# Will this change to a Trainium2 kernel pass its check?

The kernel runs 3 model parts in a row (siglip, confl, internlm) on the 8 cores of one Trainium2 chip. It is written with Tile and Bass and kept as a source tree under src/, which a build step joins into one file. The check builds it, runs it in the instruction-level simulator with the race detector on, and compares the outputs with a reference. The source before the change passes.

## The change

~~~diff
--- a/src/common/exchange.py
+++ b/src/common/exchange.py
@@ -3,7 +3,6 @@
     return nc.gpsimd.remote_dma_broadcast_einops(out, src, remote_sem=sem, local_sem=s.sent, repeat="R p f -> S p R f")
 def scatter(nc, s, out, src, sem):
     return nc.gpsimd.remote_dma_broadcast_einops(out, src, remote_sem=sem, local_sem=s.sent, rearrange="R (S i) u f -> S (R i) u f")
-def credit(nc, s, sem, *bufs):
-    i = nc.gpsimd.remote_sem_update_broadcast(sem, s.sent, release=list(bufs))
-    assert i.ins.remote_sem_inc() == ARRIVE, i.ins.remote_sem_inc()
+def prepare(nc, s):
+    nc.gpsimd.remote_sem_update_broadcast(s.hello, s.sent, release=[])
 
--- a/src/common/sems.py
+++ b/src/common/sems.py
@@ -1,12 +1,12 @@
 LOCAL = """zero up_pe up_act dn_pe dn_act dn_dve at_s at_m at_e at_r at_p at_t
-at_c at_v at_x con_pool con_dve col_act fin fin1 fin2 fin3 pw_in
+at_c at_v at_x con_pool con_dve col_dve fin fin1 fin2 fin3 pw_in
 vec_in1 vec_in2 vec_in3 qk_pe qk_dve qk_act v_pe
 v_act v_dve res_pe h1_act h1_dve vec_in cst_dve vec_pe vec_dve rot_pe rot_dve
 rot_act tab_pe tab_dve norm_in row_in glu_pe glu_act glu_dve cv_pe cv_dve cv_tr
-cv_act sent norm_in2 kt_pe kt_act il_pe il_dve il_act il_sq fold_dve il_fold
+cv_act sent kt_pe kt_act il_pe il_dve il_act il_sq fold_dve il_fold
 fold_pe fold_w fold_k hand_pe y_dve""".split()
 HALVES = ["own_pe", "own_dve", "own_act", "res_in"]
-REMOTE = ["gat0", "gat1", "sct00", "sct01", "sct10", "sct11", "conv", "yout0", "yout1", "yout2", "last", "free"]
+REMOTE = ["gat0", "gat1", "sct00", "sct01", "sct10", "sct11", "conv", "yout0", "yout1", "yout2", "last", "free", "hello"]
 class Sems:
     def __init__(self, tc):
         for n in LOCAL:
--- a/src/confl/plan.py
+++ b/src/confl/plan.py
@@ -39,12 +39,12 @@
 def norm_rows(nc, s, ins, rows):
     for i, n in enumerate(NORM):
         for j in range(2):
-            nc.gpsimd.dma_start(out=rows[2 * i + j, :], in_=ins["confl_" + ("g_", "b_")[j] + n]).then_inc(s.row_in, 16)
+            nc.sync.dma_start(out=rows[2 * i + j, :], in_=ins["confl_" + ("g_", "b_")[j] + n]).then_inc(s.row_in, 16)
 def norms(nc, a, s, rows):
     nc.sync.wait_ge(s.row_in, 160)
     for g in range(4):
         src = rows[:, 256 * g : 256 * g + 256].unsqueeze(0).broadcast_to([32, 10, 256])
-        nc.sync.dma_start(out=a["normL"][32 * g : 32 * g + 32, :, :], in_=src).then_inc(s.norm_in2, 16)
+        nc.sync.dma_start(out=a["normL"][32 * g : 32 * g + 32, :, :], in_=src).then_inc(s.norm_in, 16)
 def load_last(nc, a, stream, ins, which):
     name, k = ("f2up", 8) if which == F2UP else ("f2down", 4)
     stream.load(nc.sync, which, a[f"cw_{name}"][:, :, :], rows(ins[f"confl_w_{name}"], k))
--- a/src/confl/tables.py
+++ b/src/confl/tables.py
@@ -32,5 +32,5 @@
 def loaded(nc, s, stream):
     for i, _ in plan.ROW.values():
         nc.tensor.wait_ge(*stream.at(i))
-    nc.vector.wait_ge(s.norm_in2, 64)
+    nc.vector.wait_ge(s.norm_in, 192)
 
--- a/src/prologue.py
+++ b/src/prologue.py
@@ -1,4 +1,4 @@
-from src.common import consts, vectors
+from src.common import consts, exchange, vectors
 from src.common.exchange import ARRIVE
 from src.confl import plan as cplan
 from src.internlm import plan as iplan
@@ -11,7 +11,7 @@
     vectors.load(nc.sync, vs, a["rowS"], s.vec_in, slice(splan.FIRST))
     splan.load(nc, a, stream, ins)
     consts.make(nc, a, s)
-    qkv.clear(nc, a, s)
+    exchange.prepare(nc, s)
     cplan.vectors(vc, vt, ins)
     iplan.vectors(vc, vt, ins)
     cplan.vectors_pid(vc, ins, pid)
@@ -22,15 +22,15 @@
     nc.tensor.wait_ge(s.con_dve, 1)
     ps = a.f32(7, vs.w)
     vectors.columns(nc, a, vs, a["rowS"], ps, (s.vec_in, 16 * splan.FIRST), s.vec_pe, slice(0, 18))
-    nc.scalar.wait_ge(s.vec_pe, 1)
-    nc.scalar.copy(a["biasA"][:, :], ps[:, 0:9])
-    nc.scalar.copy(a["gainA"][:, :], ps[:, 9:18]).then_inc(s.col_act, 1)
+    nc.vector.wait_ge(s.vec_pe, 1)
+    nc.vector.tensor_copy(a["biasA"][:, :], ps[:, 0:9])
+    nc.vector.tensor_copy(a["gainA"][:, :], ps[:, 9:18]).then_inc(s.col_dve, 1)
     return pid
 def weights(nc, a, s, stream, ins, rows):
-    splan.load_rows(nc, a, s, stream, ins)
     cplan.norm_rows(nc, s, ins, rows)
     nc.sync.wait_ge(s.gat[1], ARRIVE)
     splan.load_rest(nc, a, s, stream, ins)
+    splan.load_rows(nc, a, s, stream, ins)
     cplan.load(nc, a, stream, ins)
     cplan.norms(nc, a, s, rows)
 def later(nc, a, s, stream, ins):
@@ -64,7 +64,7 @@
     iplan.values(nc, a, stream, ins, 6, 8)
 def columns(nc, a, s, vs, vt, vc):
     ps = a.f32(7, vs.w)
-    nc.tensor.wait_ge(s.col_act, 1)
+    nc.tensor.wait_ge(s.col_dve, 1)
     vectors.columns(nc, a, vs, a["rowS"], ps, (s.vec_in1, 16 * (len(vs.loads) - splan.FIRST)), s.vec_pe, slice(18, None))
     vectors.keep(nc, ps, a["vecS"][:, 0 : vs.w], (s.vec_pe, 2), s.vec_dve)
     for i, (vec, row, sem, out) in enumerate(((vt, "rowT", s.vec_in3, "taps"), (vc, "rowC", s.vec_in2, "vecC"))):
--- a/src/schedule.py
+++ b/src/schedule.py
@@ -175,7 +175,7 @@
         nc.scalar.wait_ge(s.yout2, 16 * 4)
         nc.scalar.wait_ge(s.il_dve, 13)
         nc.scalar.nop().then_inc(s.fin3, 1)
-        nc.gpsimd.wait_ge(s.sent, 16 * (24 + 14 + 16 + 4 + 4))
+        nc.gpsimd.wait_ge(s.sent, 16 * (1 + 24 + 14 + 16 + 4 + 4))
         nc.gpsimd.wait_ge(s.last, 16 * 4)
         nc.gpsimd.nop().then_inc(s.fin2, 1)
     for i in (0, 2, 1):
--- a/src/siglip/plan.py
+++ b/src/siglip/plan.py
@@ -15,13 +15,13 @@
 def load(nc, a, stream, ins):
     g = lambda n: ins[f"siglip_{n}"]
     for i, n in enumerate(("w_q", "w_k", "w_v")):
-        stream.load(nc.sync, WQ + i, a["sw_qkv"][:, i, :, :], rows(g(n), 9))
+        stream.load(nc.scalar, WQ + i, a["sw_qkv"][:, i, :, :], rows(g(n), 9))
 def load_rows(nc, a, s, stream, ins):
     g = lambda n: ins[f"siglip_{n}"]
     for i, n in ((BO, "b_o"), (BD, "b_down")):
         stream.load(nc.sync, i, a["brow"][:, i - BO, :], g(n).rearrange("(g w) -> g w", g=4))
     for i, n in enumerate(("g_m", "b_m")):
-        spread(nc.gpsimd, a["normS"][:, i, :], g(n), s.norm_in)
+        spread(nc.sync, a["normS"][:, i, :], g(n), s.norm_in)
 def load_rest(nc, a, s, stream, ins):
     g = lambda n: ins[f"siglip_{n}"]
     put = lambda i, out, in_: stream.load(nc.sync, i, out, in_)
--- a/src/siglip/qkv.py
+++ b/src/siglip/qkv.py
@@ -7,14 +7,13 @@
 ACT = mybir.ActivationFunctionType
 BANKS = (4, 7, 5, 6)
 def clear(nc, a, s):
-    nc.gpsimd.wait_ge(s.con_pool, 1)
     for n in ("sw_o", "qT", "kT", "mixT"):
         x = nc.gpsimd.memset(a[n][64:128, :, :], 0.0)
     x.then_inc(s.zero, 1)
 FOLD = 3
 def fold(nc, a, s, stream, part):
     t, w, ps, bias = nc.tensor, a["sw_qkv"], a.f32(FOLD, 6), a["biasA"]
-    t.wait_ge(s.col_act, 1)
+    t.wait_ge(s.col_dve, 1)
     t.wait_ge(*stream.at(plan.WQ + part))
     for hd in range(HEADS):
         out = ps[0:DH, 2 * part + hd : 2 * part + hd + 1]
@@ -22,12 +21,11 @@
             x = t.matmul(out, w[:, part, c, hd * DH : hd * DH + DH], bias[:, c : c + 1], start=c == 0, stop=c == K - 1, skip_group_check=True)
     part == 2 and x.then_inc(s.fold_pe, 1)
 def scale(nc, a, s, stream, i):
-    nc.vector.wait_ge(s.col_act, 1)
     nc.vector.wait_ge(*stream.at(plan.WQ + i))
     gain = a["gainA"][:, :].unsqueeze(2).broadcast_to([128, K, QKV])
     nc.vector.tensor_tensor(a["sg_qkv"][:, i, :, :], a["sw_qkv"][:, i, :, :], gain, ALU.mult).then_inc(s.fold_w, 1)
 def scale_k(nc, a, s, stream):
-    nc.scalar.wait_ge(s.col_act, 1)
+    nc.scalar.wait_ge(s.col_dve, 1)
     nc.scalar.wait_ge(*stream.at(plan.WK))
     for c in range(K):
         x = nc.scalar.activation(a["sg_qkv"][:, 1, c, :], a["sw_qkv"][:, 1, c, :], ACT.Copy, scale=a["gainA"][:, c : c + 1])
--- a/src/siglip/start.py
+++ b/src/siglip/start.py
@@ -11,6 +11,7 @@
         entry.settle(nc, a, s, h)
         own.launch(nc, a, s, h, -1, W, h == 0)
         qkv.scale(nc, a, s, stream, 2 * h)
+    qkv.clear(nc, a, s)
     qkv.scale_k(nc, a, s, stream)
     for part in range(3):
         qkv.fold(nc, a, s, stream, part)
~~~

## Review

The change moves loads between queues, replaces the credit helper by a hello broadcast, and moves column copies from scalar to vector. Question: where in src are norm_in, norm_in2, row_in, col_act, zero, sent, free, credit and fin2 used?

~~~text
$ grep -rnE 'norm_in|row_in|col_act|s\.zero|s\.sent|s\.free|hello|credit|con_pool|fin2|normS|normL' src
src/prologue.py:27:    nc.scalar.copy(a["gainA"][:, :], ps[:, 9:18]).then_inc(s.col_act, 1)
src/prologue.py:67:    nc.tensor.wait_ge(s.col_act, 1)
src/schedule.py:162:    done = {(s.fin, 1): [full[0][:, :]], (s.fin1, 1): [full[2][:, :]], (s.fin3, 1): [full[1][:, :]], (s.fin2, 1): a.listed(None, range(8)) + [norms[:, :]]}
src/schedule.py:178:        nc.gpsimd.wait_ge(s.sent, 16 * (24 + 14 + 16 + 4 + 4))
src/schedule.py:180:        nc.gpsimd.nop().then_inc(s.fin2, 1)
src/internlm/mix.py:34:    sem, rounds = ((s.sct[1][0], 7), (s.sct[1][1], 7), (s.conv, 2), (s.free, 1))[n]
src/common/outputs.py:6:        nc.gpsimd.remote_dma_broadcast_einops(out, part, remote_sem=sem, local_sem=s.sent, repeat="R u i w -> S R u i w")
src/common/outputs.py:9:    nc.gpsimd.remote_dma_broadcast_einops(every, part, remote_sem=sem, local_sem=s.sent, repeat="R q i w -> S (R i) q w")
src/common/consts.py:9:    p.affine_select(ident[:, :], ident[:, :], [[-1, 128]], ALU.is_equal, 0.0, base=0, channel_multiplier=1).then_inc(s.con_pool, 1)
src/common/consts.py:12:    v.wait_ge(s.con_pool, 1)
src/common/plan.py:44:    yield chain(86272, 94464, ("normS", BF, 128, 2, 288), ("normL", BF, 128, 10, 256))
src/common/exchange.py:3:    return nc.gpsimd.remote_dma_broadcast_einops(out, src, remote_sem=sem, local_sem=s.sent, repeat="R p f -> S p R f")
src/common/exchange.py:5:    return nc.gpsimd.remote_dma_broadcast_einops(out, src, remote_sem=sem, local_sem=s.sent, rearrange="R (S i) u f -> S (R i) u f")
src/common/exchange.py:6:def credit(nc, s, sem, *bufs):
src/common/exchange.py:7:    i = nc.gpsimd.remote_sem_update_broadcast(sem, s.sent, release=list(bufs))
src/common/sems.py:2:at_c at_v at_x con_pool con_dve col_act fin fin1 fin2 fin3 pw_in
src/common/sems.py:5:rot_act tab_pe tab_dve norm_in row_in glu_pe glu_act glu_dve cv_pe cv_dve cv_tr
src/common/sems.py:6:cv_act sent norm_in2 kt_pe kt_act il_pe il_dve il_act il_sq fold_dve il_fold
src/confl/chain.py:24:    return a["normL"][:, 2 * n, :], a["normL"][:, 2 * n + 1, :]
src/confl/tables.py:35:    nc.vector.wait_ge(s.norm_in2, 64)
src/confl/plan.py:42:            nc.gpsimd.dma_start(out=rows[2 * i + j, :], in_=ins["confl_" + ("g_", "b_")[j] + n]).then_inc(s.row_in, 16)
src/confl/plan.py:44:    nc.sync.wait_ge(s.row_in, 160)
src/confl/plan.py:47:        nc.sync.dma_start(out=a["normL"][32 * g : 32 * g + 32, :, :], in_=src).then_inc(s.norm_in2, 16)
src/siglip/chain.py:9:    own.normalize(nc, a, s, h, 0, W, EPS, a["normS"][:, 0, :], a["normS"][:, 1, :])
src/siglip/attn.py:13:    nc.vector.wait_ge(s.norm_in, 128)
src/siglip/plan.py:24:        spread(nc.gpsimd, a["normS"][:, i, :], g(n), s.norm_in)
src/siglip/plan.py:31:    nc.sync.wait_ge(s.zero, 1)
src/siglip/qkv.py:10:    nc.gpsimd.wait_ge(s.con_pool, 1)
src/siglip/qkv.py:13:    x.then_inc(s.zero, 1)
src/siglip/qkv.py:17:    t.wait_ge(s.col_act, 1)
src/siglip/qkv.py:25:    nc.vector.wait_ge(s.col_act, 1)
src/siglip/qkv.py:30:    nc.scalar.wait_ge(s.col_act, 1)
src/siglip/qkv.py:53:        eng.wait_ge(s.zero, 1)
~~~

The grep listed one wait on norm_in (src/siglip/attn.py line 13, 128) and one on norm_in2. Question: in which order does src/schedule.py call sattn.run and tables.loaded?

~~~text
$ cat -n src/schedule.py | sed -n '1,80p'
1	from concourse import mybir
2	from src import prologue
3	from src.common import outputs, own, plan, vectors
4	from src.common.arena import Arena
5	from src.common.sems import Sems
6	from src.common.stream import Stream
7	from src.common.warm import table, warm
8	from src.confl import attn, chain, conv, ff, tables
9	from src.confl import plan as cplan
10	from src.confl import qkv as cqkv
11	from src.internlm import keys, mix, scores, spread
12	from src.internlm import qkv as iqkv
13	from src.siglip import attn as sattn
14	from src.siglip import chain as schain
15	from src.siglip import ff as sff
16	from src.siglip import start
17	ACT = mybir.ActivationFunctionType
18	BF = mybir.dt.bfloat16
19	def blocks(nc, a, s, stream, ins, pid, vs, vc, vt, full):
20	    S, C = (lambda n: a["vecS"][:, vs.col[n] :]), (lambda n: a["vecC"][:, vc.col[n] :])
21	    C1 = lambda n: C(n)[:, 0:1]
22	    key = lambda c: keys.chunk(nc, a, s, stream, c, (4, 7))
23	    got = lambda h, k, factor, seeded=False: chain.collect(nc, a, s, h, k, factor, seeded)
24	    take = lambda h: chain.handover(nc, a, s, h, 1, 288)
25	    go = lambda h, k, n: chain.settle(nc, a, s, h, k, n)
26	    out = lambda h, k: own.launch(nc, a, s, h, k, 256)
27	    keep = lambda h, k: own.save(nc, a, s, h, k, 256)
28	    sattn.run(nc, a, s, stream)
29	    table(nc, a, ACT.Gelu_apprx_tanh, 0)
30	    warm(nc, a, 5, 4)
31	    schain.settle(nc, a, s, 0)
32	    own.launch(nc, a, s, 0, 0, 288)
33	    cplan.load_gated(nc, a, s, ins, pid)
34	    schain.collect(nc, a, s, 1)
35	    warm(nc, a, 4, 4)
36	    schain.settle(nc, a, s, 1)
37	    own.launch(nc, a, s, 1, 0, 288)
38	    warm(nc, a, 7, 4)
39	    up_bias = a["vecS"][:, vs.col["b_up"] : vs.col["b_up"] + 4], S("b_up_t")
40	    sff.up(nc, a, s, stream, 0, up_bias, {})
41	    tables.loaded(nc, s, stream)
42	    tables.expand(nc, a, s, stream, a["taps"])
43	    cqkv.clear(nc, a, s)
44	    sff.down(nc, a, s, stream, 0, {})
45	    sff.up(nc, a, s, stream, 1, up_bias, {3: lambda: take(0), 4: lambda: go(0, 1, 0)})
46	    sff.down(nc, a, s, stream, 1, {1: lambda: out(0, 1)})
47	    table(nc, a, ACT.Silu, 1)
48	    tables.turn(nc, a, s)
49	    warm(nc, a, 3, 4)
50	    up1 = lambda h, hooks: ff.up(nc, a, s, stream, h, "f1", 10 + 4 * h, 3, C("b_f1up"), cplan.F1UP, hooks)
51	    down1 = lambda h, hooks: ff.down(nc, a, s, stream, h, "f1", 10 + 4 * h, (24 + 4 * h, 16 + 4 * h, 8), cplan.F1DOWN, hooks)
52	    up1(0, {2: lambda: take(1), 3: lambda: go(1, 1, 0)})
53	    down1(0, {0: lambda: out(1, 1)})
54	    nc.tensor.wait_ge(s.tab_dve, 3)
55	    key(0)
56	    nc.tensor.wait_ge(s.up_act, 14)
57	    warm(nc, a, 4, 0)
58	    up1(1, {2: lambda: got(0, 2, 0.5), 3: lambda: go(0, 2, 1)})
59	    own.launch(nc, a, s, 0, 2, 256, False)
60	    down1(1, {})
61	    own.seed(nc, a, s, 1, 2, 256)
62	    nc.tensor.wait_ge(s.kt_act, 2)
63	    warm(nc, a, 5, 4)
64	    cqkv.project(nc, a, s, stream, 0, 4, (24, 8), C1, {0: lambda: got(1, 2, 0.5, True), 1: lambda: go(1, 2, 1)})
65	    out(1, 2)
66	    cqkv.rotate(nc, a, s, 0)
67	    warm(nc, a, 12, 5)
68	    cqkv.project(nc, a, s, stream, 1, 4, (24, 8), C1)
69	    table(nc, a, ACT.Exp, 2)
70	    cqkv.rotate(nc, a, s, 1)
71	    keep(1, 2)
72	    for h in range(2):
73	        outputs.send(nc, s, full[0], a[f"y0_{h}"][:, :], h, s.yout0)
74	    attn.run(nc, a, s, stream, 8, 4, (32, 24, 8), 3)
75	    table(nc, a, ACT.Sigmoid, 3)
76	    go(0, 3, 2)
77	    out(0, 3)
78	    key(1)
79	    keep(0, 3)
80	    got(1, 3, 1.0, True)
~~~

The blocks list showed tables.loaded at line 41 after sattn.run at line 28. Question: which loads does src/siglip/plan.py put on each queue?

~~~text
$ cat -n src/siglip/plan.py | sed -n '1,50p'
1	from src.common.vectors import spread
2	from src.siglip.config import DH
3	WQ, WK, WV, BO, BD, UP, DOWN, DOWN_T, WO = range(9)
4	FIRST = 2
5	def vectors(vec, ins):
6	    g = lambda n: ins[f"siglip_{n}"]
7	    for n in ("b_a", "g_a"):
8	        vec.add(n, g(n), 9)
9	    for n in ("b_q", "b_k", "b_v"):
10	        vec.add(n, g(n), 1, 2)
11	    vec.add("b_up", g("b_up")[0:512], 4)
12	    vec.add("b_up_t", g("b_up")[512:538])
13	def rows(w, k):
14	    return w.rearrange("(p c) n -> p c n", c=k)
15	def load(nc, a, stream, ins):
16	    g = lambda n: ins[f"siglip_{n}"]
17	    for i, n in enumerate(("w_q", "w_k", "w_v")):
18	        stream.load(nc.sync, WQ + i, a["sw_qkv"][:, i, :, :], rows(g(n), 9))
19	def load_rows(nc, a, s, stream, ins):
20	    g = lambda n: ins[f"siglip_{n}"]
21	    for i, n in ((BO, "b_o"), (BD, "b_down")):
22	        stream.load(nc.sync, i, a["brow"][:, i - BO, :], g(n).rearrange("(g w) -> g w", g=4))
23	    for i, n in enumerate(("g_m", "b_m")):
24	        spread(nc.gpsimd, a["normS"][:, i, :], g(n), s.norm_in)
25	def load_rest(nc, a, s, stream, ins):
26	    g = lambda n: ins[f"siglip_{n}"]
27	    put = lambda i, out, in_: stream.load(nc.sync, i, out, in_)
28	    put(UP, a["sw_up"][:, :, :], rows(g("w_up"), 9))
29	    put(DOWN, a["sw_down"][:, 0:4, :], rows(g("w_down")[0:512, :], 4))
30	    put(DOWN_T, a["sw_down"][0:26, 4, :], g("w_down")[512:538, :])
31	    nc.sync.wait_ge(s.zero, 1)
32	    put(WO, a["sw_o"][0:DH, :, :], g("w_o").rearrange("(h p) n -> p h n", p=DH))
~~~

The change moves clear into src/siglip/start.py, whose body was not printed in the earlier results. Question: which vector and scalar work stands ahead of the new place of clear?

~~~text
$ cat -n src/siglip/start.py | sed -n '1,40p'
1	from src.common import own
2	from src.common.warm import warm
3	from src.siglip import entry, qkv
4	from src.siglip.config import W
5	def run(nc, a, s, stream, cols, finish):
6	    for h in range(2):
7	        entry.statistics(nc, a, s, h)
8	    for h in range(2):
9	        own.average(nc, a, s, h, -1)
10	    for h in range(2):
11	        entry.settle(nc, a, s, h)
12	        own.launch(nc, a, s, h, -1, W, h == 0)
13	        qkv.scale(nc, a, s, stream, 2 * h)
14	    qkv.scale_k(nc, a, s, stream)
15	    for part in range(3):
16	        qkv.fold(nc, a, s, stream, part)
17	    finish()
18	    entry.residual(nc, a)
19	    qkv.biases(nc, a, s, cols)
20	    warm(nc, a, 4, 2)
21	    for h in range(2):
22	        qkv.keys(nc, a, s, h)
23	        qkv.order(nc, a, s, h)
24	    qkv.keep(nc, a, s)
25	    qkv.values(nc, a, s)
~~~

Question: does src/common/stream.py give one semaphore per load, or counts shared by several loads or queues?

~~~text
$ cat -n src/common/stream.py | sed -n '1,60p'
1	RING = 16
2	class Stream:
3	    def __init__(self, tc):
4	        self.ring, self.place = [tc.alloc_semaphore(f"load{i}") for i in range(RING)], {}
5	    def at(self, key):
6	        i = self.place[key]
7	        return self.ring[i % RING], 16 * (i // RING + 1)
8	    def load(self, eng, key, out, in_):
9	        assert key not in self.place, key
10	        i = self.place[key] = len(self.place)
11	        if i >= RING:
12	            eng.wait_ge(self.ring[i % RING], 16 * (i // RING))
13	        eng.dma_start(out=out, in_=in_).then_inc(self.ring[i % RING], 16)
~~~

The plan of siglip showed two spread calls raising norm_in; their number of transfers remains unseen. Question: how many increments does each spread in src/common/vectors.py make?

~~~text
$ cat -n src/common/vectors.py | sed -n '1,60p'
1	class Vectors:
2	    def __init__(self):
3	        self.n, self.w, self.col, self.loads, self.cuts = 0, 0, {}, [], []
4	    def add(self, name, ap, k=1, blocks=1, starts=(0,)):
5	        n = ap.shape[0]
6	        self.col[name] = self.w
7	        self.loads.append((self.n, n, ap))
8	        for b in range(blocks):
9	            m = n // blocks
10	            for c in range(k):
11	                self.cuts += [(self.w, self.n + b * m + c, m // k, k, p) for p in starts]
12	                self.w += 1
13	        self.n += n
14	def load(eng, vec, row, sem, part=slice(None)):
15	    for lo, n, ap in vec.loads[part]:
16	        eng.dma_start(out=row[:, lo : lo + n], in_=ap.rearrange("(r n) -> r n", r=1)).then_inc(sem, 16)
17	def columns(nc, a, vec, row, ps, loaded, sem, part=slice(None)):
18	    t, one = nc.tensor, a["ident"][0:1, 0:1]
19	    if not part.start:
20	        t.matmul(ps, a["ident"][:, :], a["sel"][:, 0, 16:17].broadcast_to([128, vec.w]), start=True, stop=True, skip_group_check=True)
21	    t.wait_ge(*loaded)
22	    for w, lo, n, k, p in vec.cuts[part]:
23	        x = t.matmul(ps[p : p + n, w : w + 1], row[:, lo : lo + (n - 1) * k + 1 : k], one, start=True, stop=True, skip_group_check=True)
24	    x.then_inc(sem, 1)
25	def keep(nc, ps, out, ready, sem):
26	    nc.vector.wait_ge(*ready)
27	    nc.vector.tensor_copy(out, ps).then_inc(sem, 1)
28	def spread(eng, out, ap, sem):
29	    W = out.shape[1]
30	    for g in range(4):
31	        row = ap[g * W : g * W + W].rearrange("(r w) -> r w", r=1)
32	        eng.dma_start(out=out[32 * g : 32 * g + 32, :], in_=row.broadcast_to([32, W])).then_inc(sem, 16)
~~~

Lines 1 to 80 of src/schedule.py showed the blocks, not yet the calls of first and weights. Question: in which order does run() call first, start, weights and blocks?

~~~text
$ cat -n src/schedule.py | sed -n '160,200p'
160	    full = [nc.dram_tensor(f"full{i}", list(o.shape), BF) for i, o in enumerate(rows)]
161	    norms = nc.dram_tensor("norms", [10, 1024], BF)
162	    done = {(s.fin, 1): [full[0][:, :]], (s.fin1, 1): [full[2][:, :]], (s.fin3, 1): [full[1][:, :]], (s.fin2, 1): a.listed(None, range(8)) + [norms[:, :]]}
163	    with tc.tile_critical(name="layers", done=done):
164	        pid = prologue.first(nc, a, s, stream, ins, vs, vc, vt)
165	        start.run(nc, a, s, stream, a["vecS"][:, vs.col["b_q"] :], lambda: prologue.columns(nc, a, s, vs, vt, vc))
166	        prologue.weights(nc, a, s, stream, ins, norms[:, :])
167	        prologue.later(nc, a, s, stream, ins)
168	        blocks(nc, a, s, stream, ins, pid, vs, vc, vt, full)
169	        tail(nc, a, s, full)
170	        mix.values(nc, a, s, stream)
171	        mix.project(nc, a, s, stream)
172	        nc.gpsimd.wait_ge(s.y_dve, 4)
173	        outputs.send(nc, s, full[1], a["y1_0"][:, :], 0, s.yout2)
174	        mix.collect(nc, a, s)
175	        nc.scalar.wait_ge(s.yout2, 16 * 4)
176	        nc.scalar.wait_ge(s.il_dve, 13)
177	        nc.scalar.nop().then_inc(s.fin3, 1)
178	        nc.gpsimd.wait_ge(s.sent, 16 * (24 + 14 + 16 + 4 + 4))
179	        nc.gpsimd.wait_ge(s.last, 16 * 4)
180	        nc.gpsimd.nop().then_inc(s.fin2, 1)
181	    for i in (0, 2, 1):
182	        outputs.store(nc.sync, rows[i], full[i])
183	    nc.sync.dma_start(out=outs[2][:, :], in_=a["y2all"][:, :, :].rearrange("p q w -> p (q w)"))
~~~

The grep showed attn.py line 13 waiting for 128 on norm_in, which the change would let 12 transfers reach. Question: what does src/siglip/attn.py have the vector engine and others do before line 13?

~~~text
$ cat -n src/siglip/attn.py | sed -n '1,60p'
1	from src.common import attention, mlp
2	from src.siglip import chain, plan
3	from src.siglip.config import D, DH
4	def run(nc, a, s, stream):
5	    q = lambda hd, t: a["qT"][:, hd, t * 128 : t * 128 + 128]
6	    k = lambda hd: a["kT"][:, hd, :]
7	    v = lambda c, hd: a["V"][:, c, hd * DH : hd * DH + DH]
8	    mix = lambda hd, h: a["mixT"][0:DH, hd, h * 256 : h * 256 + 256]
9	    for sem in (s.qk_dve, s.qk_act, s.v_act, s.v_dve):
10	        nc.tensor.wait_ge(sem, 2)
11	    for load in (plan.BO, plan.BD):
12	        nc.tensor.wait_ge(*stream.at(load))
13	    nc.vector.wait_ge(s.norm_in, 128)
14	    half0 = project(nc, a, s, stream, 0)
15	    attention.run(nc, a, s, 0, q, k, v, mix, lambda hd: a["qkvb"][0:DH, 4 + hd : 5 + hd], DH, 0, 5, {8: half0[0:3], 9: half0[3:6]})
16	    mlp.down(project(nc, a, s, stream, 1), {})
17	    chain.collect(nc, a, s, 0)
18	def project(nc, a, s, stream, h):
19	    lhs = lambda m, u: a["mixT"][:, m, h * 256 + u * 128 : h * 256 + u * 128 + 128]
20	    ready = [(s.at_x, 2 * h + 1), (s.at_x, 2 * h + 2)]
21	    return mlp.steps(nc, a, s, h, (6 * h, 2 * h, 4 * h), D, lhs, [128, 128], a["sw_o"], ready, stream.at(plan.WO), (1, 2, 4, 5))
~~~

Question: does cplan.load in src/confl/plan.py make sync wait for anything behind attn.py line 13 before norms adds to norm_in?

~~~text
$ cat -n src/confl/plan.py | sed -n '1,72p'
1	from concourse import bass
2	from src.confl.config import TAPS
3	(F1UP, F1DOWN, WQ, WK, WV, WO, COS, SIN, B_F1, B_O, PW2, B_PW2, B_F2, F2UP, F2DOWN) = range(20, 35)
4	PIDS = 2
5	ROW = {"b_f1down": (B_F1, 4), "b_o": (B_O, 5), "b_pw2": (B_PW2, 6), "b_f2down": (B_F2, 7)}
6	NORM = ("f1", "a", "c", "f2", "out")
7	def vectors(vec, row, ins):
8	    g = lambda n: ins[f"confl_{n}"]
9	    for n in ("b_f1up", "b_f2up"):
10	        vec.add(n, g(n), 4)
11	    for n in ("b_q", "b_k", "b_v", "g_dw", "b_dw"):
12	        vec.add(n, g(n))
13	    row.add("taps", g("taps").rearrange("j c -> (j c)"), 1, TAPS)
14	def vectors_pid(vec, ins, pid):
15	    for i, n in enumerate(("b_u", "b_gate")):
16	        vec.add(n, ins["confl_b_pw1"][bass.ds(pid * 128 + 1024 * i, 128)])
17	def rows(w, k):
18	    return w.rearrange("(p c) n -> p c n", c=k)
19	def load(nc, a, stream, ins):
20	    g = lambda n: ins[f"confl_{n}"]
21	    put = lambda i, out, in_: stream.load(nc.sync, i, out, in_)
22	    row = lambda n: put(ROW[n][0], a["brow"][:, ROW[n][1], 0:256], g(n).rearrange("(g w) -> g w", g=4))
23	    put(F1UP, a["cw_f1up"][:, :, :], rows(g("w_f1up"), 8))
24	    put(F1DOWN, a["cw_f1down"][:, :, :], rows(g("w_f1down"), 4))
25	    for i, n in enumerate("qkv"):
26	        put(WQ + i, a["cw_qkv"][:, i, :, :], rows(g(f"w_{n}"), 8))
27	    put(WO, a["cw_o"][:, :, :], rows(g("w_o"), 1))
28	    for i, n in enumerate(("cos", "sin")):
29	        put(COS + i, a["cs"][:, i, :, :], g(n).rearrange("(p t) e -> p t e", t=4))
30	    row("b_f1down")
31	    row("b_o")
32	    put(PW2, a["cw_pw2"][:, :, :], rows(g("w_pw2"), 1))
33	    row("b_pw2")
34	    row("b_f2down")
35	def load_gated(nc, a, s, ins, pid):
36	    for i in range(2):
37	        src = rows(ins["confl_w_pw1"], 8)[:, :, bass.ds(pid * 128 + 1024 * i, 128)]
38	        nc.scalar.dma_start(out=a["cw_pw1"][:, i, :, :], in_=src).then_inc(s.pw_in, 16)
39	def norm_rows(nc, s, ins, rows):
40	    for i, n in enumerate(NORM):
41	        for j in range(2):
42	            nc.gpsimd.dma_start(out=rows[2 * i + j, :], in_=ins["confl_" + ("g_", "b_")[j] + n]).then_inc(s.row_in, 16)
43	def norms(nc, a, s, rows):
44	    nc.sync.wait_ge(s.row_in, 160)
45	    for g in range(4):
46	        src = rows[:, 256 * g : 256 * g + 256].unsqueeze(0).broadcast_to([32, 10, 256])
47	        nc.sync.dma_start(out=a["normL"][32 * g : 32 * g + 32, :, :], in_=src).then_inc(s.norm_in2, 16)
48	def load_last(nc, a, stream, ins, which):
49	    name, k = ("f2up", 8) if which == F2UP else ("f2down", 4)
50	    stream.load(nc.sync, which, a[f"cw_{name}"][:, :, :], rows(ins[f"confl_w_{name}"], k))
~~~

norms makes sync wait for row_in alone; stream waits in cplan.load reach ring places 0 to 5, loads ahead of normS. Question: what do docs say of increments of several DMAs that share one semaphore?

~~~text
$ grep -rnE 'SemaphoreRace|[Ss]emaphore race|partial(ly)? (wait|count|increment)|intermediate (value|count|threshold)|concurrent increment|unordered increment|increments? (from|of) (two|different|several)|ambiguous' docs
(library or docs, not printed)
~~~

The docs grep pointed to docs/trainium-docs/engines/05-dma-engines.md line 152, on two transfers in flight with one semaphore. Question: what does that passage say of a wait below the total, as at attn.py line 13 with 128 of 192?

~~~text
$ cat -n docs/trainium-docs/engines/05-dma-engines.md | sed -n '148,158p'
(library or docs, not printed)
~~~

start.py lines 6 to 13 showed statistics, average, settle, launch and scale ahead of the new clear. Question: does src/siglip/entry.py drain the vector engine in settle, between the new vector write of gainA and the read in scale?

~~~text
$ cat -n src/siglip/entry.py | sed -n '1,60p'
1	from concourse import bass, mybir
2	from src.common import own
3	from src.siglip.config import EPS, W
4	ALU = mybir.AluOpType
5	def load(nc, a, s, ins, pid):
6	    for t in range(4):
7	        src = ins["siglip_x"][bass.ds(pid * 16 + 128 * t, 16), :]
8	        nc.scalar.dma_start(out=a["x64"][16 * t : 16 * t + 16, :], in_=src).then_inc(s.res_in[t // 2], 16)
9	def statistics(nc, a, s, h):
10	    r = slice(32 * h, 32 * h + 32)
11	    nc.tensor.wait_ge(s.res_in[h], 32)
12	    for g in range(4):
13	        i = nc.tensor.matmul(a.f32(h, W)[32 * g : 32 * g + 32, :], a["ident"][r, r], a["x64"][r, W * g : W * g + W], start=True, stop=True, skip_group_check=True)
14	    i.then_inc(s.res_pe, 1)
15	    nc.vector.wait_ge(s.res_pe, h + 1)
16	    own.rows(nc, a, s, h, a.f32(h, W))
17	def settle(nc, a, s, h):
18	    v = nc.vector
19	    mean, r = own.moments(nc, a, s, h, -1, EPS)
20	    v.drain()
21	    v.tensor_scalar(a[f"xn{h}"][:, :], a.f32(h, W), mean, r, ALU.subtract, ALU.mult)
22	    own.turn(nc, a, s, h, W)
23	def residual(nc, a):
24	    for h in range(2):
25	        nc.vector.tensor_copy(a["xown"][:, h, 0:W], a.f32(h, W))
~~~

The DMA page says that, with one semaphore for two transfers that overlap in time, early completions of the second can make up the count waited for on the first. Question: does the check report the shared norm_in?

## Verdict

1. The change puts normS (src/siglip/plan.py line 24) and normL (src/confl/plan.py line 47) on sync and on one semaphore, norm_in. Before, norm_in had 2 x 4 x 16 = 128, the full count for attn.py line 13, and norm_in2 had 4 x 16 = 64.
2. Now the total is 192, but attn.py line 13 still waits for 128. Sync does not wait for normS before norms: row_in counts other loads, issued earlier, and the stream waits in cplan.load (ring places 0 to 5) concern loads ahead of normS. Nothing read makes sync wait for vector to pass line 13. One queue does not help: early normL increments can fill 128 while part of normS is in flight. This likely fires, and weighs most. tables.loaded at 192 takes the full total.
3. gainA: settle drains vector (entry.py line 20) between the copy and scale; scalar and tensor wait on col_dve. Closed.
4. norms rows: row_in at 160 is the full count. Closed.
5. hello: sent gains a term of 16; the amount added and the unwaited remote signal remain open, likely harmless.

Forecast: semaphore race.

## The check

~~~text
tile_stack_siglip_confl_internlm.py: 41 modules, 1490 lines
E   concourse.bass_interp.WorkerRaceCondition: Worker process crashed during simulation: 1 (exit code 1), 2 (exit code 1), 3 (exit code 1), 4 (exit code 1), 5 (exit code 1), 6 (exit code 1), 7 (exit code 1), 8 (exit code 1)
E   Worker 1 raised bass_rust.SemaphoreRace: SP (I-708) increments semaphore 145:norm_in from 128 to 144 and is not ordered after DVE (I-776)'s wait for it >= 128, which can be met by SP (I-680) (incremented it to 16), SP (I-681) (incremented it to 32), SP (I-682) (incremented it to 48), SP (I-683) (incremented it to 64), SP (I-684) (incremented it to 80), SP (I-685) (incremented it to 96), SP (I-686) (incremented it to 112), SP (I-687) (incremented it to 128) and also by SP (I-681) (incremented it to 32), SP (I-682) (incremented it to 48), SP (I-683) (incremented it to 64), SP (I-684) (incremented it to 80), SP (I-685) (incremented it to 96), SP (I-686) (incremented it to 112), SP (I-687) (incremented it to 128) and this update: on hardware the wait may pass after either.
E   (The other workers' errors are in this exception's `raised`, and on stderr.)
1 failed
~~~

## Finding the cause

The result confirmed the shared norm_in: SP I-708 raises it from 128 to 144 without being ordered after the wait of DVE I-776 for 128. Question: does a separate semaphore for the normL transfers, with the full count of 64 in tables.loaded, remove the report and show any further one?

I-680 to I-687 are the eight normS transfers, 2 x 4 x 16 = 128 in total (spread, called in src/siglip/plan.py). I-708 is the first of the four normL transfers in norms, src/confl/plan.py line 47. The wait is src/siglip/attn.py line 13. Sync issues I-708 without waiting for vector to pass that wait, so its completions can stand in for those of a normS transfer still in flight, and normS could be read early. The change set this off by replacing norm_in2 with norm_in in src/confl/plan.py line 47, with the total of 192 in src/confl/tables.py line 35.

~~~diff
--- a/src/common/sems.py
+++ b/src/common/sems.py
@@ -3,7 +3,7 @@
 vec_in1 vec_in2 vec_in3 qk_pe qk_dve qk_act v_pe
 v_act v_dve res_pe h1_act h1_dve vec_in cst_dve vec_pe vec_dve rot_pe rot_dve
 rot_act tab_pe tab_dve norm_in row_in glu_pe glu_act glu_dve cv_pe cv_dve cv_tr
-cv_act sent kt_pe kt_act il_pe il_dve il_act il_sq fold_dve il_fold
+cv_act sent norm_in2 kt_pe kt_act il_pe il_dve il_act il_sq fold_dve il_fold
 fold_pe fold_w fold_k hand_pe y_dve""".split()
 HALVES = ["own_pe", "own_dve", "own_act", "res_in"]
 REMOTE = ["gat0", "gat1", "sct00", "sct01", "sct10", "sct11", "conv", "yout0", "yout1", "yout2", "last", "free", "hello"]
--- a/src/confl/plan.py
+++ b/src/confl/plan.py
@@ -44,7 +44,7 @@
     nc.sync.wait_ge(s.row_in, 160)
     for g in range(4):
         src = rows[:, 256 * g : 256 * g + 256].unsqueeze(0).broadcast_to([32, 10, 256])
-        nc.sync.dma_start(out=a["normL"][32 * g : 32 * g + 32, :, :], in_=src).then_inc(s.norm_in, 16)
+        nc.sync.dma_start(out=a["normL"][32 * g : 32 * g + 32, :, :], in_=src).then_inc(s.norm_in2, 16)
 def load_last(nc, a, stream, ins, which):
     name, k = ("f2up", 8) if which == F2UP else ("f2down", 4)
     stream.load(nc.sync, which, a[f"cw_{name}"][:, :, :], rows(ins[f"confl_w_{name}"], k))
--- a/src/confl/tables.py
+++ b/src/confl/tables.py
@@ -32,5 +32,5 @@
 def loaded(nc, s, stream):
     for i, _ in plan.ROW.values():
         nc.tensor.wait_ge(*stream.at(i))
-    nc.vector.wait_ge(s.norm_in, 192)
+    nc.vector.wait_ge(s.norm_in2, 64)
 
~~~

The semaphore race on norm_in should go: norm_in then totals 128 for the wait of 128, and norm_in2 totals 64 for the wait of 64. The kernel likely passes. The remaining doubt is the hello signal, whose local increment of 16 and absent waiter were not settled by the lines read.

~~~text
tile_stack_siglip_confl_internlm.py: 41 modules, 1490 lines
E   concourse.bass_interp.WorkerRaceCondition: Worker process crashed during simulation: 1 (exit code 1), 2 (exit code 1), 3 (exit code 1), 4 (exit code 1), 5 (exit code 1), 6 (exit code 1), 8 (exit code 1)
E   Worker 1 raised bass_rust.SemaphoreRace: Pool (I-3868) clears semaphore 189:hello from 16 to 0 but is not ordered after these increments of it, which may then land after it:
E     core 0 (I-239) (incremented it to 2)
E     core 7 (I-239) (incremented it to 4)
E     core 3 (I-239) (incremented it to 6)
E     core 1 (I-239) (incremented it to 8)
E     core 5 (I-239) (incremented it to 10)
E     core 6 (I-239) (incremented it to 12)
E     core 2 (I-239) (incremented it to 14)
E     core 4 (I-239) (incremented it to 16)
E   (The other workers' errors are in this exception's `raised`, and on stderr.)
1 failed
~~~

The norm_in report is gone, and the run reached a clear: Pool I-3868 clears hello from 16 to 0 without being ordered after eight remote increments of 2. Question: does a wait of gpsimd for all 16 at the end order that clear, and is any further report left?

The message names Pool I-3868, which clears semaphore 189, hello, from 16 to 0, and eight increments by I-239 of cores 0 to 7, each of 2, so 8 x 2 = 16. The change added prepare in src/common/exchange.py, which broadcasts hello, the name hello in REMOTE of src/common/sems.py, and the call in src/prologue.py, but no wait on hello. The added term 1 in the sent wait of src/schedule.py line 178 covers each core's own sends, not the arrivals from other cores. So a late arrival could land after the clear and leave a count behind. A wait for hello at 16 on gpsimd, next to the waits on sent and last, puts all eight arrivals ahead of the clear without delaying the early work.

~~~diff
--- a/src/schedule.py
+++ b/src/schedule.py
@@ -177,6 +177,7 @@
         nc.scalar.nop().then_inc(s.fin3, 1)
         nc.gpsimd.wait_ge(s.sent, 16 * (1 + 24 + 14 + 16 + 4 + 4))
         nc.gpsimd.wait_ge(s.last, 16 * 4)
+        nc.gpsimd.wait_ge(s.hello, 16)
         nc.gpsimd.nop().then_inc(s.fin2, 1)
     for i in (0, 2, 1):
         outputs.store(nc.sync, rows[i], full[i])
~~~

The report on the clear of hello should go, because Pool waits for 16, which takes all eight increments of 2, before it reaches the clear. The signal is sent early by each core, so the wait likely costs little time. The check likely passes, with outputs unchanged.

~~~text
tile_stack_siglip_confl_internlm.py: 41 modules, 1491 lines
Relative error of output 0 in the simulator: 3.646e-03
Relative error of output 1 in the simulator: 4.963e-03
Relative error of output 2 in the simulator: 6.477e-03
1 passed
~~~

The fix was run again with one part left out at a time (lines of the changed kernel):
- src/common/sems.py:6: needed; without it: E   AttributeError: 'common_sems__Sems' object has no attribute 'norm_in2'. Did you mean: 'norm_in'?
- src/confl/plan.py:47: needed; without it: E   concourse.bass_interp.WorkerRaceCondition: Worker process crashed during simulation: 1 (exit code 1), 2 (exit code 1), 3 (exit code 1), 4 (exit code 1), 5 (exit code 1), 6 (exit code 1), 7 (exit c
- src/confl/tables.py:35: needed; without it: E   concourse.bass_interp.DeadlockException: Deadlock detected!
- src/schedule.py:180: needed; without it: E   concourse.bass_interp.WorkerRaceCondition: Worker process crashed during simulation: 1 (exit code 1), 2 (exit code 1), 3 (exit code 1), 4 (exit code 1), 5 (exit code 1), 6 (exit code 1), 7 (exit c

## Why

The change fails on two semaphores. In src/confl/plan.py line 47 the four normL transfers raise norm_in, which the eight normS transfers already bring to 128. The first run's SemaphoreRace names SP I-708, raising it from 128 to 144, as not ordered after the vector engine's wait for 128 in src/siglip/attn.py line 13. With norm_in2 restored that report was gone, and the next run named Pool's clear of hello as not ordered after eight increments of 2, one from each core. With a gpsimd wait for hello at 16 in src/schedule.py the check passed.

The verdict named the right class, but its step 5 called hello likely harmless; its unwaited arrivals were a second race.

Here the wait for 128 on norm_in failed with unordered normL increments on the same semaphore, and held with the normS increments alone.

Read before the verdict: src/schedule.py:1-80, src/siglip/plan.py:1-50, src/siglip/start.py:1-40, src/common/stream.py:1-60, src/common/vectors.py:1-60, src/schedule.py:160-200, src/siglip/attn.py:1-60, src/confl/plan.py:1-72, docs/trainium-docs/engines/05-dma-engines.md:148-158, src/siglip/entry.py:1-60.
